# Will this change to a Trainium2 kernel pass its check?

The kernel runs 3 model parts in a row (siglip, confl, internlm) on the 8 cores of one Trainium2 chip. It is written with Tile and Bass and kept as a source tree under src/, which a build step joins into one file. The check builds it, runs it in the instruction-level simulator with the race detector on, and compares the outputs with a reference. The source before the change passes.

## The change

~~~diff
--- a/src/common/attn.py
+++ b/src/common/attn.py
@@ -1,5 +1,5 @@
 from concourse import mybir
-from src.common.order import aps, banks, sems
+from src.common.order import aps, banks, busy, sems
 OP, AF, AX = mybir.AluOpType, mybir.ActivationFunctionType, mybir.AxisListType
 def on_dve(i):
     return i + 1 - (i + 1) // 4
@@ -66,9 +66,10 @@
                 op = nc.vector.tensor_tensor(out, ps[lo:hi, :, 0:dh], part, OP.mult)
             op.then_inc(mo, 1)
     done = {
+        (pv, 2 * len(groups)): aps(PT, v, e.c.ones_b) + banks(e, 4, 5, 6, 7),
         (ss, 8): aps(*tensors["qk"]) + banks(e, 0, 1), (tt, 8): aps(P, e.c.ident_b) + banks(e, 2, 3), (mx, 8): aps(tensors["small"]) + banks(e, 0, 1),
         (pp, 8): aps(P, tensors["small"]) + banks(e, 0, 1), (ev, 6): aps(PT) + banks(e, 2, 3), (ea, 2): aps(PT) + banks(e, 2, 3),
-        (pv, 2 * len(groups)): aps(PT, v) + banks(e, 4, 5, 6, 7), (mo, 6 * len(groups)): aps(tensors["small"], *tensors["send"]) + banks(e, 4, 5, 6, 7),
+        (mo, 6 * len(groups)): aps(tensors["small"], *tensors["send"]) + banks(e, 4, 5, 6, 7),
         **tensors["fill"],
     }
     with e.tc.tile_critical(done=done):
@@ -82,6 +83,7 @@
             turn(i)
             if i + 2 < 8:
                 score(i + 2)
+                busy(e, 7, 2)
             if i >= 1 and (i - 1) % 4 == 3:
                 empty(i - 1)
             if i % 4 != 3:
--- a/src/common/exchange.py
+++ b/src/common/exchange.py
@@ -4,10 +4,10 @@
     def _sem(self):
         self.used += 1
         return self.cc.sems[self.used - 1]
-    def gather(self, every, mine):
+    def gather(self, every, mine, hold=False):
         sem = self._sem()
         inc = self.cc.remote_dma_broadcast_einops(every, mine, remote_sem=sem, repeat="R p f -> S p R f")
-        self.cc.wait_inc(sem, inc, acquire=[every])
+        self.cc.wait_inc(sem, inc, acquire=[every], block_collective=hold)
     def scatter(self, recv, send):
         sem = self._sem()
         inc = self.cc.remote_dma_broadcast_einops(
--- a/src/common/norm.py
+++ b/src/common/norm.py
@@ -5,15 +5,15 @@
     return row.unsqueeze(1).to_broadcast([128, K, W])
 def spread(cols, W):
     return cols.unsqueeze(2).to_broadcast([128, cols.shape[1], W])
-def ln_columns(e, x, xm, K, W, gain, bias, eps, outs, t, bank, used, after, spare=None):
+def ln_columns(e, x, xm, K, W, gain, bias, eps, outs, t, bank, used, after, spare=None, dve_only=False):
     nc, c, A = e.nc, e.c, e.A
     pe, dv, ac = sems(e, "pe", "dv", "ac")
     D, cut = K * 128, K // 2
     half = ((0, cut), (cut, K))
     cen, cb, sq, rs = t.cen[:, 0:K, 0:W], t.cb[:, 0:K, 0:W], t.sq[:, 0:K, 0:W], c.rs[:, 0:W]
     mean, var = A.f32(bank[0], W), A.f32(bank[1], W)
-    on_dve = [2, (K - cut + 1) // 2]
-    on_act = [cut - 2, K - cut - on_dve[1]]
+    on_dve = [cut, K - cut] if dve_only else [2, (K - cut + 1) // 2]
+    on_act = [cut - on_dve[0], K - cut - on_dve[1]]
     nd, na = 5 + sum(on_dve), 4 + sum(on_act)
     done = {
         (pe, 1): aps(c.ones_b, *used["x"]) + banks(e, bank[0]),
@@ -21,9 +21,12 @@
         (dv, 2): aps(*used["x"]) + banks(e, bank[0]),
         (dv, 4 + on_dve[0]): aps(*used["out"][0]), (dv, nd): aps(t.cen, t.cb, c.rs, *used["out"][1], *used["cols"]),
         (ac, 3): aps(t.sq, c.eps) + banks(e, bank[1]),
-        (ac, 3 + on_act[0]): aps(*used["out"][0]), (ac, na - 1): aps(t.cen, t.cb, c.rs, *used["out"][1], *used["cols"]),
         (ac, na): aps(c.scrap),
     }
+    done[(ac, 3)] += aps(t.cen, c.rs)
+    if not dve_only:
+        done[(ac, 3 + on_act[0])] = aps(*used["out"][0])
+        done[(ac, na - 1)] = aps(t.cb, *used["out"][1], *used["cols"])
     if spare is not None:
         done[(pe, 3)] = banks(e, spare)
     with e.tc.tile_critical(done=done):
@@ -53,7 +56,8 @@
             nc.vector.tensor_tensor(cb[:, a:b, :], cen[:, a:b, :], over(rs, b - a, W), OP.mult).then_inc(dv, 1)
             n += 1
             nc.vector.wait_ge(dv, n)
-            nc.scalar.wait_ge(dv, n)
+            if not dve_only:
+                nc.scalar.wait_ge(dv, n)
             for k in range(a, b):
                 o, g, bb = outs[i][:, k - a, :], gain[:, k : k + 1], bias[:, k : k + 1]
                 if k - a < on_dve[i]:
--- a/src/confl/conv.py
+++ b/src/confl/conv.py
@@ -25,8 +25,8 @@
                     for k in range(K):
                         h = (s.hw0, s.hw1)[k // 4][:, k % 4, :]
                         nc.tensor.matmul(ps[:, j, :], lhsT=(s.pw1a, s.pw1b)[k // 4][:, k % 4, m * 128 : (m + 1) * 128], rhs=h, start=k == 0, stop=False)
-                    pick = e.c.ident_b[0:16, m : m + 1].to_broadcast([16, WW])
-                    op = nc.tensor.matmul(ps[:, j, :], lhsT=s.rows2[0:16, :], rhs=pick, start=False, stop=True)
+                    pick = e.c.ident_b[:, m : m + 1].to_broadcast([128, WW])
+                    op = nc.tensor.matmul(ps[:, j, :], lhsT=s.rows2[:], rhs=pick, start=False, stop=True)
                 op.then_inc(pe, 1)
             sig = s.sig[:, 4 * g : 4 * g + 4, :]
             nc.scalar.wait_ge(pe, 2 * g + 1)
@@ -58,7 +58,7 @@
     nc, s = e.nc, e.cf
     nc.gpsimd.tensor_tensor(s.xb[:], s.xa[:, :, PAD : PAD + W], norm.spread(vec(s, "b_pw2"), W), OP.add)
     used = {"x": [s.cv, s.xm], "out": [[s.hn0], [s.hn1]], "cols": [s.cols]}
-    norm.ln_columns(e, s.cv, s.xm, K, W, vec(s, "g_dw"), vec(s, "b_dw"), 1, [s.hn0, s.hn1], s, [4, 5], used, AF.Silu, spare=6)
+    norm.ln_columns(e, s.cv, s.xm, K, W, vec(s, "g_dw"), vec(s, "b_dw"), 1, [s.hn0, s.hn1], s, [4, 5], used, AF.Silu, spare=6, dve_only=True)
     for i, hn in enumerate((s.hn0, s.hn1)):
         nc.scalar.activation(s.us[:, 4 * i : 4 * i + 4, :], hn[:], AF.Silu)
     used = {"src": [s.us], "x": [s.xb], "cols": [], "out": [s.xf], "copy": [s.xm]}
--- a/src/confl/load.py
+++ b/src/confl/load.py
@@ -7,6 +7,7 @@
 def rows(e):
     s, i = e.cf, e.ins
     e.stream.rows(s.rows, [(i["confl_" + n][:], 8, 128) for n in VEC])
+    e.nc.gpsimd.memset(s.rows2[:], 0.0)
     e.stream.rows(s.rows2, [(i["confl_" + n][:], r, 128) for n, r in VEC2])
     e.stream.load(s.rows3, [(s.rows3[0:120, :], i["confl_taps"].rearrange("j (k p) -> (j k) p", p=128))])
     e.stream.load(s.cst, [(s.cst[:, n, :, :], i["confl_" + c].rearrange("(t p) f -> p t f", p=128)) for n, c in enumerate(("cos", "sin"))])
--- a/src/confl/out.py
+++ b/src/confl/out.py
@@ -7,9 +7,13 @@
     s = e.cf
     used = {"x": [s.xf, s.xm], "out": [[s.yT], [s.yT]], "cols": [s.cols]}
     outs = [s.yT[:, 0:4, :], s.yT[:, 4:8, :]]
-    norm.ln_columns(e, s.xf, s.xm, K, W, vec(s, "g_out"), vec(s, "b_out"), 1, outs, s, [1, 2], used, AF.Exp)
+    norm.ln_columns(e, s.xf, s.xm, K, W, vec(s, "g_out"), vec(s, "b_out"), 1, outs, s, [1, 2], used, AF.Sqrt)
+    e.X.gather(s.zall[:], s.yT[:].rearrange("p k t -> p (k t)"), hold=True)
+def turned(e):
+    s = e.cf
     proj.back(e, s.yT, K, W, s.yn, [5], {"src": s.yT, "out": s.yn})
-    e.X.gather(s.yall[:], s.yn[:])
+def gather(e):
+    e.X.gather(e.cf.yall[:], e.cf.yn[:])
 def store(e):
     e.nc.sync.dma_start(out=e.outs[1].rearrange("(r p) f -> p r f", p=64), in_=e.cf.yall[:])
 
--- a/src/confl/plan.py
+++ b/src/confl/plan.py
@@ -62,8 +62,9 @@
     "cbw": (ACT + 23776, [128, K, WW], BF),
     "hw0": (ACT + 25024, [128, 4, WW], BF),
     "hw1": (ACT + 25664, [128, 4, WW], BF),
-    "yT": (ACT + 31744, [128, K, W], BF),
+    "yT": (ACT + 25600, [128, K, W], BF),
     "yn": (ACT + 48416, [64, 1024], BF),
-    "yall": (MID, [64, 8, 1024], BF),
+    "zall": (MID, [128, 8, K * W], BF),
+    "yall": (MID + 8192, [64, 8, 1024], BF),
 }
 
--- a/src/internlm/load.py
+++ b/src/internlm/load.py
@@ -1,19 +1,15 @@
+from src.common import consts
 from src.common.stream import blocks
-def gains(e):
-    s = e.il
-    e.stream.load(s.g16, [(s.g16[:, 8 * h : 8 * h + 8], e.ins["internlm_g_a"][1024 * h : 1024 * h + 1024].rearrange("(p j) -> p j", j=8)) for h in range(2)])
-    e.nc.gpsimd.tensor_copy(s.cols[:], s.g16[:])
+def rows(e):
+    e.stream.rows(e.il.rows, [(e.ins["internlm_g_a"][:], 16, 128)])
+def vectors(e):
+    consts.columns(e, 6, e.il.cols, e.il.rows, 16)
 def angles(e):
     s = e.il
     e.stream.whole(*[(t, e.ins["internlm_" + n][:, :].to_broadcast([128, 64])) for n, t in (("cos", s.cos), ("sin", s.sin))])
 def weights_qkv(e):
     s, i = e.il, e.ins
-    parts = []
-    for n, a, w in (("q", 0, 256), ("k", 256, 128), ("v", 384, 128)):
-        for half in range(2):
-            src = i["internlm_w_" + n][1024 * half : 1024 * half + 1024, :].rearrange("(p j) f -> p j f", j=8)
-            parts.append((s.wqkv[:, 8 * half : 8 * half + 8, a : a + w], src))
-    e.stream.load(s.wqkv, parts)
+    e.stream.load(s.wqkv, [(s.wqkv[:, :, a : a + w], blocks(i["internlm_w_" + n])) for n, a, w in (("q", 0, 256), ("k", 256, 128), ("v", 384, 128))])
 def weights_out(e):
     e.stream.whole((e.il.wo, blocks(e.ins["internlm_w_o"])))
 
--- a/src/internlm/plan.py
+++ b/src/internlm/plan.py
@@ -1,18 +1,16 @@
 from src.common.arena import ACT, BF, CONST, F32, KT, MID, W_A, W_B, W_C
-W_B_FREE = MID + 16384
 PLAN = {
-    "g16": (W_A + 49408, [128, 16], BF),
+    "rows": (MID + 11520, [128, 128], BF),
     "cols": (CONST + 5952, [128, 16], F32),
-    "cos": (W_A + 49152, [128, 64], BF),
-    "sin": (W_A + 49280, [128, 64], BF),
+    "cos": (CONST + 1824, [128, 64], BF),
+    "sin": (CONST + 1952, [128, 64], BF),
     "wqkv": (W_A + 32768, [128, 16, 512], BF),
     "wo": (W_C + 16384, [128, 16, 256], BF),
     **{f"KT{c}": (KT + 2048 * c, [128, 8, 128], BF) for c in range(16)},
     **{f"V{c}": (W_A + 8192 * c, [128, 32, 128], BF) for c in range(4)},
-    "xn": (ACT, [64, 2, 1024], BF),
+    "z": (ACT, [128, 8, 128], BF),
+    "sq": (ACT + 2048, [128, 8, 128], BF),
     "small": (ACT + 4096, [128, 128], F32),
-    "hT0": (ACT + 4608, [128, 4, 128], BF),
-    "hT1": (ACT + 5632, [128, 4, 128], BF),
     "qr": (ACT + 8704, [128, 3, 128], F32),
     "t1": (ACT + 10240, [128, 3, 128], F32),
     "t2": (ACT + 11776, [128, 3, 128], F32),
@@ -28,7 +26,7 @@
     "xres": (ACT + 22784, [128, 1024], BF),
     "y2": (ACT + 24832, [128, 256], BF),
     "yall": (W_B + 4096, [128, 8, 256], BF),
-    **{f"w{k}": (W_B_FREE + 1024 * k, [128, 512], BF) for k in range(8)},
-    "tmp": (W_B_FREE + 8192, [128, 2, 512], F32),
+    **{f"w{k}": (W_B + 8192 + 1024 * k, [128, 512], BF) for k in range(8)},
+    "tmp": (MID + 24576, [128, 2, 512], F32),
 }
 
--- a/src/internlm/qkv.py
+++ b/src/internlm/qkv.py
@@ -1,7 +1,6 @@
 from concourse import mybir
-from src.common.order import aps, banks, sems
-from src.internlm.config import EPS
-OP, AF = mybir.AluOpType, mybir.ActivationFunctionType
+from src.common.order import aps, banks, sems, table
+OP, AF, AX = mybir.AluOpType, mybir.ActivationFunctionType, mybir.AxisListType
 def merge(e, blocks):
     nc, s, (dv,) = e.nc, e.il, sems(e, "dv")
     n = len(blocks)
@@ -11,71 +10,57 @@
             nc.vector.tensor_scalar(tmp, s.wqkv[:, 8 + k, :], s.cols[:, 8 + k : 9 + k], None, op0=OP.mult).then_inc(dv, 1)
             nc.vector.wait_ge(dv, 2 * i + 1)
             nc.vector.scalar_tensor_tensor(s.w[k][:], s.wqkv[:, k, :], s.cols[:, k : k + 1], tmp, op0=OP.mult, op1=OP.add).then_inc(dv, 1)
-def norm(e):
-    nc, s, A, y1 = e.nc, e.il, e.A, e.cf.yall
-    pe, dv, ac, po = sems(e, "pe", "dv", "ac", "po")
-    ssq = s.small[0:64, 0:2]
-    xn = s.xn[:].rearrange("p r (f j) -> p r f j", j=8)
-    done = {
-        (ac, 2): aps(y1), (ac, 3): aps(s.hT1, *s.stats) + banks(e, 1), (dv, 3): aps(y1, *s.stats), (dv, 4): aps(s.hT0) + banks(e, 0),
-        (po, 1): aps(e.c.mhalf, *s.stats), (pe, 2): aps(s.xn, e.c.ident_b) + banks(e, 0, 1),
-    }
-    with e.tc.tile_critical(done=done):
-        for r in range(2):
-            nc.scalar.activation(s.xn[:, r, :], y1[:, 6 + r, :], AF.Square, accum_out=ssq[:, r : r + 1]).then_inc(ac, 1)
-        nc.vector.wait_ge(ac, 2)
-        nc.vector.tensor_scalar(ssq, ssq, 1.0 / 1024, EPS, op0=OP.mult, op1=OP.add).then_inc(dv, 1)
-        nc.gpsimd.wait_ge(dv, 1)
-        nc.gpsimd.tensor_tensor(ssq, ssq, e.c.mhalf[0:64, 0:2], OP.pow).then_inc(po, 1)
-        nc.vector.wait_ge(po, 1)
-        for r in range(2):
-            nc.vector.tensor_scalar(s.xn[:, r, :], y1[:, 6 + r, :], ssq[:, r : r + 1], None, op0=OP.mult).then_inc(dv, 1)
-        for i, hT in enumerate((s.hT0, s.hT1)):
-            ps = A.bf(i, 4, 2, 64)
-            for r in range(2):
-                nc.tensor.wait_ge(dv, 2 + r)
-                for k in range(4):
-                    op = nc.tensor.transpose(ps[:, k, r, :], xn[:, r, :, 4 * i + k], e.c.ident_b[0:64, 0:64])
-            op.then_inc(pe, 1)
-        nc.vector.wait_ge(pe, 1)
-        nc.vector.tensor_copy(s.hT0[:], A.bf(0, 4, 128)).then_inc(dv, 1)
-        nc.scalar.wait_ge(pe, 2)
-        nc.scalar.copy(s.hT1[:], A.bf(1, 4, 128)).then_inc(ac, 1)
 def residual(e):
     s = e.il
     for r in range(2):
         e.nc.sync.dma_start(out=s.xres[64 * r : 64 * r + 64, :], in_=e.cf.yall[:, 6 + r, :])
 def qkv(e):
-    nc, s, A = e.nc, e.il, e.A
+    nc, s, A, z = e.nc, e.il, e.A, e.cf.zall
     pe, dv, ac = sems(e, "pe", "dv", "ac")
-    new = s.small[:, 8:10]
+    new, rs = s.small[:, 8:10], s.small[:, 0:1]
     done = {
-        (pe, 3): aps(s.hT0, s.hT1, *s.w, s.qr, e.c.ident_f) + banks(e, 2, 3, 4), (ac, 1): aps(s.vb) + banks(e, 3),
-        (dv, 5): aps(s.qT, s.t2, s.cos, s.sin) + banks(e, 2, 4), (dv, 7): aps(s.qr, s.t1, *s.stats),
+        (pe, 4): aps(s.z, s.sq, *s.w, s.qr, e.c.ones_b, e.c.ident_f) + banks(e, 0, 1, 2, 3), (dv, 1): aps(z),
+        (ac, 3): aps(s.z, s.sq, s.vb, e.c.eps, *s.stats) + banks(e, 1, 2), (ac, 4): aps(e.c.scrap),
+        (dv, 7): aps(s.qT, s.t2, s.cos, s.sin) + banks(e, 0, 3), (dv, 9): aps(s.z, s.qr, s.t1, *s.stats),
     }
     with e.tc.tile_critical(done=done):
-        for bank, a, b in ((2, 0, 384), (3, 384, 512)):
+        nc.vector.tensor_copy(s.z[:].rearrange("p k (r t) -> p k r t", r=2), z[:, 6:8, :].rearrange("p r (k t) -> p k r t", k=8)).then_inc(dv, 1)
+        nc.scalar.wait_ge(dv, 1)
+        nc.scalar.activation(s.sq[:], s.z[:], AF.Square).then_inc(ac, 1)
+        nc.tensor.wait_ge(dv, 1)
+        for bank, a, b in ((0, 0, 384), (2, 0, 0), (1, 384, 512)):
+            if bank == 2:
+                nc.tensor.wait_ge(ac, 1)
             for k in range(8):
-                hT = (s.hT0, s.hT1)[k // 4][:, k % 4, :]
-                op = nc.tensor.matmul(A.f32(bank, b - a), lhsT=hT, rhs=s.w[k][:, a:b], start=k == 0, stop=k == 7)
+                if bank == 2:
+                    op = nc.tensor.matmul(A.f32(2, 1), lhsT=s.sq[:, k, :], rhs=e.c.ones_b[:, 0:1], start=k == 0, stop=k == 7)
+                else:
+                    op = nc.tensor.matmul(A.f32(bank, b - a), lhsT=s.z[:, k, :], rhs=s.w[k][:, a:b], start=k == 0, stop=k == 7)
             op.then_inc(pe, 1)
         nc.scalar.wait_ge(pe, 2)
-        nc.scalar.copy(s.vb[:], A.f32(3, 128)).then_inc(ac, 1)
-        raw = A.f32(2, 3, 2, 64)
+        nc.scalar.activation(rs, A.f32(2, 1), AF.Sqrt, bias=e.c.eps[:, 0:1], scale=1.0 / 1024).then_inc(ac, 1)
+        nc.vector.wait_ge(ac, 2)
+        nc.vector.reciprocal(rs, rs).then_inc(dv, 1)
+        nc.vector.wait_ge(dv, 2)
+        nc.scalar.wait_ge(dv, 2)
+        nc.scalar.wait_ge(pe, 3)
+        nc.scalar.activation(s.vb[:], A.f32(1, 128), AF.Copy, scale=rs).then_inc(ac, 1)
+        table(e, AF.Exp).then_inc(ac, 1)
+        raw = A.f32(0, 6, 64)
         t1, t2, qr = (x[:].rearrange("p n (c f) -> p n c f", c=2) for x in (s.t1, s.t2, s.qr))
-        nc.vector.wait_ge(pe, 1)
-        for t, tab in ((t1, s.cos), (t2, s.sin)):
-            nc.vector.tensor_tensor(t, raw, tab[:].unsqueeze(1).unsqueeze(1).to_broadcast([128, 3, 2, 64]), OP.mult).then_inc(dv, 1)
-        nc.vector.wait_ge(dv, 2)
+        for t, tab in ((s.t1, s.cos), (s.t2, s.sin)):
+            halves, six = t[:].rearrange("p n (c f) -> p (n c) f", c=2), tab[:].unsqueeze(1).to_broadcast([128, 6, 64])
+            nc.vector.scalar_tensor_tensor(halves, raw, rs, six, op0=OP.mult, op1=OP.mult).then_inc(dv, 1)
+        nc.vector.wait_ge(dv, 4)
         nc.vector.tensor_tensor(qr[:, :, 0, :], t1[:, :, 0, :], t2[:, :, 1, :], OP.subtract).then_inc(dv, 1)
         nc.vector.tensor_tensor(qr[:, :, 1, :], t1[:, :, 1, :], t2[:, :, 0, :], OP.add).then_inc(dv, 1)
-        nc.tensor.wait_ge(dv, 4)
+        nc.tensor.wait_ge(dv, 6)
         for g in range(2):
-            op = nc.tensor.transpose(A.f32(4, 2, 128)[:, g, :], s.qr[:, g, :], e.c.ident_f[:])
+            op = nc.tensor.transpose(A.f32(3, 2, 128)[:, g, :], s.qr[:, g, :], e.c.ident_f[:])
         op.then_inc(pe, 1)
-        nc.vector.wait_ge(pe, 3)
-        nc.vector.tensor_copy(s.qT[:], A.f32(4, 2, 128)).then_inc(dv, 1)
+        nc.vector.wait_ge(pe, 4)
+        nc.vector.tensor_copy(s.qT[:], A.f32(3, 2, 128)).then_inc(dv, 1)
         nc.vector.tensor_tensor(s.t1[:, 0:2, :], s.qr[:, 0:2, :], s.qr[:, 2:3, :].to_broadcast([128, 2, 128]), OP.mult).then_inc(dv, 1)
-        nc.vector.wait_ge(dv, 6)
-        nc.vector.tensor_reduce(new, s.t1[:, 0:2, :], axis=mybir.AxisListType.X, op=OP.add).then_inc(dv, 1)
+        nc.vector.wait_ge(dv, 8)
+        nc.vector.tensor_reduce(new, s.t1[:, 0:2, :], axis=AX.X, op=OP.add).then_inc(dv, 1)
 
--- a/src/main.py
+++ b/src/main.py
@@ -22,7 +22,7 @@
     e.A = Arena(nc)
     e.c, e.sg, e.cf = e.A.place_all(consts.PLAN), e.A.place_all(SG_PLAN, "sg_"), e.A.place_all(CF_PLAN, "cf_")
     e.il = e.A.place_all(IL_PLAN, "il_")
-    arrivals = [getattr(s, n) for s in (e.sg, e.cf) for n in ("mixr", "hall0", "hall1", "rall", "recv0", "recv1", "recv2", "yall")] + [e.cf.halo, e.il.mall, e.il.yall]
+    arrivals = [getattr(s, n) for s in (e.sg, e.cf) for n in ("mixr", "hall0", "hall1", "rall", "recv0", "recv1", "recv2", "yall")] + [e.cf.halo, e.cf.zall, e.il.mall, e.il.yall]
     e.il.KT, e.il.V = [getattr(e.il, f"KT{c}") for c in range(16)], [getattr(e.il, f"V{c}") for c in range(4)]
     e.il.w = [getattr(e.il, f"w{k}") for k in range(8)]
     e.il.stats = [e.il.small]
@@ -31,7 +31,7 @@
     e.stream = Stream(e)
     with tc.manual_schedule():
         consts.build(e)
-        with tc.collective(replica_groups=[list(range(8))], shared_outs=[t[:] for t in arrivals], sems=29) as cc:
+        with tc.collective(replica_groups=[list(range(8))], shared_outs=[t[:] for t in arrivals], sems=30) as cc:
             e.X = Exchange(cc)
             run(e)
 
--- a/src/schedule.py
+++ b/src/schedule.py
@@ -5,10 +5,12 @@
 from src.siglip import attn as sg_attn, ffn as sg_ffn, load as sg_load, norm_in, proj as sg_proj, qkv as sg_qkv
 def siglip(e):
     sg_load.first(e)
+    keep_warm(e, 5, 14)
     norm_in.norm_in(e)
     sg_load.vectors(e)
     sg_load.weights(e)
     cf_load.rows(e)
+    il_load.rows(e)
     consts.edges(e)
     cf_load.weights_ffn1(e)
     sg_qkv.qkv(e)
@@ -18,33 +20,36 @@
     keep_warm(e, 6, 3)
     sg_proj.project(e)
     cf_load.vectors(e)
+    il_load.vectors(e)
     cf_load.rotary(e)
     cf_ffn.prepare(e, "f1", e.cf.f1up, 6)
     e.stream.after(e.sg.hall1)
     cf_load.weights_qkv(e)
     cache.load_values(e, range(0, 2))
+    cf_load.diagonals(e, range(0, 1))
     sg_ffn.up(e)
-    cf_load.diagonals(e, range(0, 4))
+    cf_load.diagonals(e, range(1, 2))
     sg_ffn.down(e)
     cf_qkv.prepare(e)
     sg_ffn.total(e)
 def confl(e):
     cf_ffn.norm_first(e)
+    cf_load.diagonals(e, range(2, 5))
     keep_warm(e, 7, 6)
     e.stream.after(e.cf.hall1)
     cf_load.weights_out(e)
-    cf_load.weights_pw1(e, 0)
+    il_load.angles(e)
     cf_ffn.first(e)
-    cf_load.diagonals(e, range(4, 8))
+    cf_load.diagonals(e, range(5, 8))
     keep_warm(e, 6, 8)
     cf_ffn.total(e)
     cf_qkv.halo(e)
     cf_qkv.normed(e)
     keep_warm(e, 7, 8)
     e.stream.after(e.cf.hall1)
+    cf_load.weights_pw1(e, 0)
     cf_load.weights_pw1(e, 1)
     cf_load.weights_pw2(e)
-    cache.load_keys(e, range(0, 8))
     cf_qkv.qkv(e)
     cf_attn.attention(e)
     cf_proj.window(e)
@@ -52,37 +57,39 @@
     cf_proj.project(e)
     e.stream.after(e.cf.mixr)
     cf_load.weights_ffn2(e)
+    cache.load_keys(e, range(0, 8))
+    conv.gate(e)
+    il_load.weights_qkv(e)
     cache.load_keys(e, range(8, 16))
-    conv.gate(e)
-    cache.load_values(e, range(2, 4))
-    il_load.gains(e)
-    il_load.angles(e)
-    il_load.weights_qkv(e)
     cf_ffn.prepare(e, "f2", e.cf.f2up, 0)
     conv.taps(e)
     conv.finish(e)
     e.pid_dve = e.nc.vector.partition_id()
     cf_ffn.norm_second(e)
     cache.turn_keys(e, range(0, 3))
+    e.stream.after(e.cf.hall1)
+    cache.load_values(e, range(2, 4))
     cf_ffn.second(e)
     cache.turn_keys(e, range(3, 7))
     il_qkv.merge(e, range(0, 4))
     cf_ffn.total(e)
-    il_load.weights_out(e)
     cf_out.output(e)
+    cf_out.turned(e)
     sg_ffn.turned(e)
-    cache.turn_keys(e, range(7, 13))
+    cache.turn_keys(e, range(7, 12))
     il_qkv.merge(e, range(4, 8))
 def internlm(e):
-    il_qkv.norm(e)
+    e.stream.after(e.cf.zall)
+    il_load.weights_out(e)
+    il_qkv.qkv(e)
+    cf_out.gather(e)
     sg_ffn.gather(e)
+    cache.turn_keys(e, range(12, 16))
+    il_attn.scores(e)
+    il_attn.mix(e)
     il_qkv.residual(e)
     cf_out.store(e)
     sg_ffn.store(e)
-    il_qkv.qkv(e)
-    cache.turn_keys(e, range(13, 16))
-    il_attn.scores(e)
-    il_attn.mix(e)
     il_out.output(e)
 def run(e):
     siglip(e)
~~~

## Review

The diff places the tile rows of internlm at MID + 11520, zall at MID, yall at MID + 8192, and tmp at MID + 24576, and moves cos and sin to CONST. Which tiles of the other plans lie on MID, and where do the region bases start?

~~~text
$ grep -rnE '\bMID\b|^(ACT|CONST|KT|W_A|W_B|W_C|MID)|CONST \+' src
src/internlm/plan.py:1:from src.common.arena import ACT, BF, CONST, F32, KT, MID, W_A, W_B, W_C
src/internlm/plan.py:2:W_B_FREE = MID + 16384
src/internlm/plan.py:5:    "cols": (CONST + 5952, [128, 16], F32),
src/common/arena.py:6:CONST = 0
src/common/arena.py:7:W_A = 6144
src/common/arena.py:8:W_B = 55872
src/common/arena.py:9:W_C = 72256
src/common/arena.py:10:KT = 96832
src/common/arena.py:11:MID = 129600
src/common/arena.py:12:ACT = 160320
src/common/consts.py:6:    "ident_b": (CONST + 0, [128, 128], BF),
src/common/consts.py:7:    "ident_f": (CONST + 256, [128, 128], F32),
src/common/consts.py:8:    "ones_f": (CONST + 768, [128, 128], F32),
src/common/consts.py:9:    "ones_b": (CONST + 1280, [128, 128], BF),
src/common/consts.py:10:    "edge": (CONST + 1536, [128, 2], F32),
src/common/consts.py:11:    "rotT": (CONST + 1568, [128, 128], BF),
src/common/consts.py:12:    "rs": (CONST + 2112, [128, 80], F32),
src/common/consts.py:13:    "mhalf": (CONST + 5632, [128, 4], F32),
src/common/consts.py:14:    "eps": (CONST + 6048, [128, 2], F32),
src/common/consts.py:15:    "scrap": (CONST + 6080, [128, 2], F32),
src/confl/plan.py:1:from src.common.arena import ACT, BF, CONST, F32, MID, W_A, W_B, W_C
src/confl/plan.py:4:    "rows": (MID + 8448, [128, 128], BF),
src/confl/plan.py:6:    "rows3": (MID + 8704, [128, 128], BF),
src/confl/plan.py:7:    "cst": (MID + 8960, [128, 2, 4, 32], BF),
src/confl/plan.py:8:    "rep": (MID + 9472, [128, 2, 4, 128], BF),
src/confl/plan.py:9:    "cols": (CONST + 2432, [128, 128], F32),
src/confl/plan.py:10:    "cols2": (CONST + 2944, [128, 36], F32),
src/confl/plan.py:11:    "b16": (CONST + 5664, [128, 128], BF),
src/confl/plan.py:12:    "taps": (CONST + 3104, [128, 120], F32),
src/confl/plan.py:13:    "cos": (CONST + 3584, [128, 512], BF),
src/confl/plan.py:14:    "sin": (CONST + 4608, [128, 512], BF),
src/confl/plan.py:24:    **{f"diag{k}": (MID + 3840 * k, [128, 15, 128], BF) for k in range(8)},
src/confl/plan.py:67:    "yall": (MID, [64, 8, 1024], BF),
src/siglip/plan.py:1:from src.common.arena import ACT, BF, CONST, F32, MID, W_A, W_B
src/siglip/plan.py:4:    "rows": (MID + 8192, [128, 128], BF),
src/siglip/plan.py:5:    "cols": (CONST + 1824, [128, 72], F32),
src/siglip/plan.py:6:    "b16": (CONST + 5920, [128, 9], BF),
~~~

The bases are printed: MID 129600, ACT 160320, CONST 0, and the siglip tile cols holds CONST + 1824 to + 2112, where the diff now puts cos and sin of internlm. Which other siglip tiles share bytes with rows, cos, sin, z, zall and the moved weights?

~~~text
$ cat -n src/siglip/plan.py | sed -n '1,60p'
1	from src.common.arena import ACT, BF, CONST, F32, MID, W_A, W_B
2	from src.siglip.config import K, W
3	PLAN = {
4	    "rows": (MID + 8192, [128, 128], BF),
5	    "cols": (CONST + 1824, [128, 72], F32),
6	    "b16": (CONST + 5920, [128, 9], BF),
7	    "wqkv": (W_A, [128, K, 432], BF),
8	    "wo": (W_A + 7776, [128, K, 1152], BF),
9	    "wup": (W_A + 28512, [128, K, 538], BF),
10	    "wdown": (W_A + 38208, [128, 5, 1152], BF),
11	    **{f"xin{t}": (ACT + 2304 * t, [128, 1152], BF) for t in range(4)},
12	    "xn": (ACT + 9216, [128, 4, 1152], BF),
13	    "hT": (ACT + 18432, [128, K, 512], BF),
14	    "qk": (ACT + 27648, [128, 4, 512], BF),
15	    "v": (ACT + 31744, [128, 4, 2, 73], BF),
16	    "P": (ACT + 32928, [128, 3, 512], BF),
17	    "PT": (ACT + 36000, [128, 2, 4, 512], BF),
18	    "small": (ACT + 44192, [128, 80], F32),
19	    "mixs": (ACT + 44512, [64, 8, 144], BF),
20	    "mixr": (ACT + 46816, [64, 8, 144], BF),
21	    "xo": (ACT + 49120, [64, 1152], BF),
22	    "mixT": (ACT, [128, K, W], BF),
23	    "x1": (ACT + 1152, [128, K, W], F32),
24	    "xb": (ACT + 3456, [128, K, W], F32),
25	    "rall": (ACT + 5760, [128, 8, W], F32),
26	    "sq": (ACT + 8064, [128, K, W], BF),
27	    "hall0": (ACT + 9216, [128, 8, 4 * W], BF),
28	    "hall1": (ACT + 13312, [128, 8, 5 * W], BF),
29	    "h0": (ACT + 18432, [128, 4, W], BF),
30	    "h1": (ACT + 18944, [128, 5, W], BF),
31	    **{f"hid{m}": (ACT + 19584 + 1024 * m, [128, 512], BF) for m in range(5)},
32	    "xm": (ACT + 24704, [128, K, W], BF),
33	    **{f"send{i}": (ACT + 27648 + 3072 * i, [128, 8, 192], BF) for i in range(3)},
34	    **{f"recv{i}": (ACT + 36864 + 3072 * i, [128, 8, 192], BF) for i in range(3)},
35	    "yT": (ACT + 47264, [128, K, W], BF),
36	    "yn": (W_B, [64, 1152], BF),
37	    "yall": (ACT + 28672, [64, 8, 1152], BF),
38	}
~~~

The grep gave siglip cols at CONST + 1824, and the schedule hunks call sg_ffn.total before il_load.angles but sg_ffn.turned and sg_ffn.gather much later. Which of the functions in that module read siglip cols or tiles on ACT?

~~~text
$ cat -n src/siglip/ffn.py | sed -n '1,60p'
1	from concourse import mybir
2	from src.common import ffn as f
3	from src.common import fold, proj
4	from src.siglip.config import FF, K, W
5	AF = mybir.ActivationFunctionType
6	def prepare(e):
7	    s = e.sg
8	    e.nc.vector.tensor_copy(s.b16[:], s.cols[:, 36:45])
9	    up = s.cols[:, 63:68]
10	    fold.fold(e, s.wup, K, [(0, FF, up, 1.0, up)], s.cols[:, 27:36], s.b16, 5, {"b16": s.b16, "cols": [s.cols]})
11	def up(e):
12	    s = e.sg
13	    hid = [s.hid0, s.hid1, s.hid2, s.hid3, s.hid4]
14	    f.up(e, [s.hall0, s.hall1], s.rall, K, s.wup, FF, s.cols[:, 63:68], AF.Gelu_apprx_tanh, hid, [s.cols])
15	def down(e):
16	    s = e.sg
17	    hid, recv = [s.hid0, s.hid1, s.hid2, s.hid3, s.hid4], [s.recv0, s.recv1, s.recv2]
18	    f.down(e, hid, FF, s.wdown, [s.send0, s.send1, s.send2], recv)
19	def total(e):
20	    s = e.sg
21	    f.total(e, [s.recv0, s.recv1, s.recv2], 1.0, s.xb, [s.yT], [s.xb])
22	def turned(e):
23	    s = e.sg
24	    proj.back(e, s.yT, K, W, s.yn, [5, 6], {"src": s.yT, "out": s.yn})
25	def gather(e):
26	    e.X.gather(e.sg.yall[:], e.sg.yn[:])
27	def store(e):
28	    e.nc.sync.dma_start(out=e.outs[0].rearrange("(r p) f -> p r f", p=64), in_=e.sg.yall[:])
~~~

Region bases are known from the arena lines; the diff moves yT to ACT + 25600, adds zall and shifts yall on MID. Which confl tiles overlap ACT + 25600 to + 26624, MID to + 24576, and rows2?

~~~text
$ cat -n src/confl/plan.py | sed -n '1,70p'
1	from src.common.arena import ACT, BF, CONST, F32, MID, W_A, W_B, W_C
2	from src.confl.config import K, W, WW
3	PLAN = {
4	    "rows": (MID + 8448, [128, 128], BF),
5	    "rows2": (W_C + 22528, [128, 128], BF),
6	    "rows3": (MID + 8704, [128, 128], BF),
7	    "cst": (MID + 8960, [128, 2, 4, 32], BF),
8	    "rep": (MID + 9472, [128, 2, 4, 128], BF),
9	    "cols": (CONST + 2432, [128, 128], F32),
10	    "cols2": (CONST + 2944, [128, 36], F32),
11	    "b16": (CONST + 5664, [128, 128], BF),
12	    "taps": (CONST + 3104, [128, 120], F32),
13	    "cos": (CONST + 3584, [128, 512], BF),
14	    "sin": (CONST + 4608, [128, 512], BF),
15	    "f1up": (W_B, [128, K, 512], BF),
16	    "f1down": (W_B + 8192, [128, 4, 1024], BF),
17	    "wqkv": (W_C, [128, K, 384], BF),
18	    "wo": (W_C + 6144, [128, K, 1024], BF),
19	    "pw1a": (W_A + 16384, [128, 4, 2048], BF),
20	    "pw1b": (W_A + 32768, [128, 4, 2048], BF),
21	    "pw2": (W_B, [128, K, 1024], BF),
22	    "f2up": (W_C, [128, K, 512], BF),
23	    "f2down": (W_C + 8192, [128, 4, 1024], BF),
24	    **{f"diag{k}": (MID + 3840 * k, [128, 15, 128], BF) for k in range(8)},
25	    "xf": (ACT, [128, K, W], F32),
26	    "xb": (ACT + 2048, [128, K, W], F32),
27	    "cen": (ACT + 4096, [128, K, WW], F32),
28	    "sq": (ACT + 6592, [128, K, WW], BF),
29	    "h0": (ACT + 7840, [128, 4, W], BF),
30	    "h1": (ACT + 8352, [128, 4, W], BF),
31	    "hall0": (ACT + 9216, [128, 8, 4 * W], BF),
32	    "hall1": (ACT + 13312, [128, 8, 4 * W], BF),
33	    **{f"hid{m}": (ACT + 22528 + 1024 * m, [128, 512], BF) for m in range(4)},
34	    "rall": (ACT + 18432, [128, 8, W], F32),
35	    "xm": (ACT + 50464 - 32, [128, K, W], BF),
36	    "cb": (ACT + 51456, [128, K, W], BF),
37	    **{f"send{i}": (ACT + 27648 + 3072 * i, [128, 8, 192 if i < 2 else 128], BF) for i in range(3)},
38	    **{f"recv{i}": (ACT + 36864 + 3072 * i, [128, 8, 192 if i < 2 else 128], BF) for i in range(3)},
39	    "hs": (ACT + 17408, [128, K, 14], F32),
40	    "halo": (ACT + 22528, [128, 10, K, 14], F32),
41	    "qraw": (ACT + 27648, [128, 2, 512], BF),
42	    "qk": (ACT + 29696, [128, 2, 512], BF),
43	    "t1": (ACT + 31744, [128, 2, 512], BF),
44	    "t2": (ACT + 36864, [128, 2, 512], BF),
45	    "v": (ACT + 40960, [128, 4, 2, 65], BF),
46	    "P": (ACT + 17856, [128, 3, 512], BF),
47	    "small": (ACT + 20928, [128, 64], F32),
48	    "PT": (ACT + 31744, [128, 2, 4, 526], BF),
49	    "mixs": (ACT + 42016, [78, 8, 128], BF),
50	    "vT": (ACT + 44064, [128, 512], BF),
51	    "mixr": (ACT + 45088, [78, 8, 128], BF),
52	    "mixT": (ACT + 21184, [128, K, WW], BF),
53	    "xw": (ACT + 31744, [128, K, WW], F32),
54	    "xa": (ACT + 34240, [128, K, WW], F32),
55	    "sig": (ACT + 36736, [128, K, WW], F32),
56	    "u": (ACT + 39232, [128, K, WW], BF),
57	    "cv": (ACT + 27648, [128, K, W], F32),
58	    "hn0": (ACT + 29696, [128, 4, W], BF),
59	    "hn1": (ACT + 30208, [128, 4, W], BF),
60	    "us": (ACT + 40480, [128, K, W], BF),
61	    "xaw": (ACT + 22528, [128, K, WW], BF),
62	    "cbw": (ACT + 23776, [128, K, WW], BF),
63	    "hw0": (ACT + 25024, [128, 4, WW], BF),
64	    "hw1": (ACT + 25664, [128, 4, WW], BF),
65	    "yT": (ACT + 31744, [128, K, W], BF),
66	    "yn": (ACT + 48416, [64, 1024], BF),
67	    "yall": (MID, [64, 8, 1024], BF),
68	}
~~~

Siglip yall spans ACT + 28672 to + 47104 (8 times 1152 times 2), yT ends at ACT + 48416, and confl hid3 shares ACT + 25600 with the moved yT. Hazards: arrivals in yall, zall and siglip yall, lost waits in ln_columns, busy on bank 7, stream order. Which internlm tiles lie in those ranges?

~~~text
$ cat -n src/internlm/plan.py | sed -n '1,40p'
1	from src.common.arena import ACT, BF, CONST, F32, KT, MID, W_A, W_B, W_C
2	W_B_FREE = MID + 16384
3	PLAN = {
4	    "g16": (W_A + 49408, [128, 16], BF),
5	    "cols": (CONST + 5952, [128, 16], F32),
6	    "cos": (W_A + 49152, [128, 64], BF),
7	    "sin": (W_A + 49280, [128, 64], BF),
8	    "wqkv": (W_A + 32768, [128, 16, 512], BF),
9	    "wo": (W_C + 16384, [128, 16, 256], BF),
10	    **{f"KT{c}": (KT + 2048 * c, [128, 8, 128], BF) for c in range(16)},
11	    **{f"V{c}": (W_A + 8192 * c, [128, 32, 128], BF) for c in range(4)},
12	    "xn": (ACT, [64, 2, 1024], BF),
13	    "small": (ACT + 4096, [128, 128], F32),
14	    "hT0": (ACT + 4608, [128, 4, 128], BF),
15	    "hT1": (ACT + 5632, [128, 4, 128], BF),
16	    "qr": (ACT + 8704, [128, 3, 128], F32),
17	    "t1": (ACT + 10240, [128, 3, 128], F32),
18	    "t2": (ACT + 11776, [128, 3, 128], F32),
19	    "vb": (ACT + 13824, [128, 128], BF),
20	    "qT": (ACT + 14080, [128, 2, 128], BF),
21	    "st": (ACT + 14592, [128, 2, 128], F32),
22	    "pf": (ACT + 15616, [128, 2, 128], F32),
23	    "pb": (ACT + 16640, [128, 2, 128], BF),
24	    "PT": (ACT + 17152, [128, 2, 128], BF),
25	    "pdiag": (ACT + 17664, [128, 2, 128], BF),
26	    "mixT": (ACT + 18176, [128, 256], BF),
27	    "mall": (ACT + 18688, [128, 8, 256], BF),
28	    "xres": (ACT + 22784, [128, 1024], BF),
29	    "y2": (ACT + 24832, [128, 256], BF),
30	    "yall": (W_B + 4096, [128, 8, 256], BF),
31	    **{f"w{k}": (W_B_FREE + 1024 * k, [128, 512], BF) for k in range(8)},
32	    "tmp": (W_B_FREE + 8192, [128, 2, 512], F32),
33	}
~~~

Internlm tiles on ACT end at + 25344, so none lies in siglip yall (+ 28672 to + 47104) or the moved yT; w0 to w7 start at W_B + 8192, behind siglip yn. Next, the attn.py hunk: when are the pv matmuls of bank 7 live, compared with busy(e, 7, 2)?

~~~text
$ cat -n src/common/attn.py | sed -n '8,87p'
8	    ss, tt, mx, pp, ev, ea, pv, mo = sems(e, "ss", "tt", "mx", "pp", "ev", "ea", "pv", "mo")
9	    fl = fill.sem
10	    width = windows[0][4]
11	    groups = sorted({w[0] for w in windows})
12	    per = len(windows) // len(groups)
13	    def score(i):
14	        h, t = divmod(i, 4)
15	        if i >= 2:
16	            nc.tensor.wait_ge(pp, i - 1)
17	        nc.tensor.matmul(A.f32(i % 2, 512), lhsT=q[h][:, t * 128 : (t + 1) * 128], rhs=k[h], start=True, stop=True).then_inc(ss, 1)
18	    def exponent(i):
19	        nc.vector.wait_ge(ss, i + 1)
20	        nc.vector.tensor_reduce(nm[:, i : i + 1], A.f32(i % 2, 512), axis=AX.X, op=OP.max, negate=True).then_inc(mx, 1)
21	        nc.scalar.wait_ge(mx, i + 1)
22	        if i >= 3:
23	            nc.scalar.wait_ge(tt, i - 2)
24	        nc.scalar.activation(P[:, i % 3, :], A.f32(i % 2, 512), AF.Exp, bias=nm[:, i : i + 1]).then_inc(pp, 1)
25	    def turn(i):
26	        nc.tensor.wait_ge(pp, i + 1)
27	        if i >= 2:
28	            nc.tensor.wait_ge(ev, on_dve(i - 2))
29	            nc.tensor.wait_ge(ea, (i - 1) // 4)
30	        pt = A.bf(2 + i % 2, 4, 128)
31	        for kt in range(4):
32	            op = nc.tensor.transpose(pt[:, kt, :], P[:, i % 3, kt * 128 : (kt + 1) * 128], e.c.ident_b[:])
33	        op.then_inc(tt, 1)
34	    def empty(i):
35	        h, t = divmod(i, 4)
36	        dst, src = PT[:, h, :, pad + t * 128 : pad + (t + 1) * 128], A.bf(2 + i % 2, 4, 128)
37	        if i % 4 == 3:
38	            nc.scalar.wait_ge(tt, i + 1)
39	            nc.scalar.copy(dst, src).then_inc(ea, 1)
40	        else:
41	            nc.vector.wait_ge(tt, i + 1)
42	            nc.vector.tensor_copy(dst, src).then_inc(ev, 1)
43	    def mix(h):
44	        nc.tensor.wait_ge(ev, on_dve(4 * h + 3))
45	        nc.tensor.wait_ge(ea, h + 1)
46	        nc.tensor.wait_ge(fl, fill.v_ready)
47	        for n, (bank, part, parts, first, w) in enumerate(windows):
48	            ps = A.f32(bank + len(groups) * h, parts, dh + 1)[0:w, part, :]
49	            for kt in range(4):
50	                op = nc.tensor.matmul(ps, lhsT=PT[:, h, kt, first : first + w], rhs=v[:, kt, h, :], start=kt == 0, stop=kt == 3)
51	            if (n + 1) % per == 0:
52	                op.then_inc(pv, 1)
53	    def finish(h):
54	        for n, bank in enumerate(groups):
55	            g = len(groups) * h + n
56	            parts = windows[n * per][2]
57	            ps, d = A.f32(bank + len(groups) * h, parts, dh + 1)[0:width], den[0:width, g * per : (g + 1) * per]
58	            nc.vector.wait_ge(pv, g + 1)
59	            nc.vector.tensor_scalar(d, ps[:, :, dh], 0.5, None, op0=OP.max).then_inc(mo, 1)
60	            nc.vector.wait_ge(mo, 3 * g + 1)
61	            nc.vector.reciprocal(d, d).then_inc(mo, 1)
62	            nc.vector.wait_ge(mo, 3 * g + 2)
63	            rows = send(h, n)
64	            for j, (lo, hi, out) in enumerate(rows):
65	                part = d[lo:hi].unsqueeze(2).to_broadcast([hi - lo, per, dh])
66	                op = nc.vector.tensor_tensor(out, ps[lo:hi, :, 0:dh], part, OP.mult)
67	            op.then_inc(mo, 1)
68	    done = {
69	        (ss, 8): aps(*tensors["qk"]) + banks(e, 0, 1), (tt, 8): aps(P, e.c.ident_b) + banks(e, 2, 3), (mx, 8): aps(tensors["small"]) + banks(e, 0, 1),
70	        (pp, 8): aps(P, tensors["small"]) + banks(e, 0, 1), (ev, 6): aps(PT) + banks(e, 2, 3), (ea, 2): aps(PT) + banks(e, 2, 3),
71	        (pv, 2 * len(groups)): aps(PT, v) + banks(e, 4, 5, 6, 7), (mo, 6 * len(groups)): aps(tensors["small"], *tensors["send"]) + banks(e, 4, 5, 6, 7),
72	        **tensors["fill"],
73	    }
74	    with e.tc.tile_critical(done=done):
75	        score(0)
76	        score(1)
77	        exponent(0)
78	        for i in range(8):
79	            fill(i)
80	            if i + 1 < 8:
81	                exponent(i + 1)
82	            turn(i)
83	            if i + 2 < 8:
84	                score(i + 2)
85	            if i >= 1 and (i - 1) % 4 == 3:
86	                empty(i - 1)
87	            if i % 4 != 3:
~~~

The attention lines hold the pv side; the diff also imports busy, calls table and keep_warm, and lengthens done. What do these helpers in order.py emit, on which operands, and with which semaphores?

~~~text
$ grep -rnE '.*' src/common/order.py
1:from concourse import mybir
2:AF = mybir.ActivationFunctionType
3:SEMS = {
4:    "pe": "PE", "ss": "PE scores", "tt": "PE turned", "pv": "PE mixes", "fp": "PE fill",
5:    "dv": "DVE", "mx": "DVE maxima", "ev": "DVE evacuations", "mo": "DVE mixes",
6:    "ac": "ACT", "pp": "ACT exponentials", "ea": "ACT evacuations", "fe": "ACT fill",
7:    "po": "Pool",
8:}
9:def allocate(e):
10:    e.sem = {n: e.tc.alloc_semaphore(n) for n in SEMS}
11:def sems(e, *names):
12:    return [e.sem[n] for n in names]
13:def table(e, func):
14:    return e.nc.scalar.activation(e.c.scrap[:, 1:2], e.c.scrap[:, 0:1], func)
15:def busy(e, bank, n):
16:    ones = e.c.ones_b
17:    for _ in range(n):
18:        op = e.nc.tensor.matmul(e.A.f32(bank, 512), lhsT=ones[:], rhs=ones[:, 0:1].to_broadcast([128, 512]), start=True, stop=True)
19:    return op
20:def keep_warm(e, bank, n):
21:    pe = e.sem["pe"]
22:    with e.tc.tile_critical(done={(pe, 1): [e.c.ones_b[:], *banks(e, bank)]}):
23:        busy(e, bank, n).then_inc(pe, 1)
24:def aps(*tensors):
25:    return [t[:] for t in tensors]
26:def banks(e, *numbers):
27:    return [e.A.bank[b][:] for b in numbers]
~~~

The diff moves cen and rs of ln_columns from the entry (ac, na - 1) to count 3 of ac; cb stays in that entry, which is now made only without dve_only. Which ac instruction is the last reader or writer of cen, cb, rs and the columns, and which counts does each dv wait reach with dve_only?

~~~text
$ cat -n src/common/norm.py | sed -n '8,80p'
8	def ln_columns(e, x, xm, K, W, gain, bias, eps, outs, t, bank, used, after, spare=None):
9	    nc, c, A = e.nc, e.c, e.A
10	    pe, dv, ac = sems(e, "pe", "dv", "ac")
11	    D, cut = K * 128, K // 2
12	    half = ((0, cut), (cut, K))
13	    cen, cb, sq, rs = t.cen[:, 0:K, 0:W], t.cb[:, 0:K, 0:W], t.sq[:, 0:K, 0:W], c.rs[:, 0:W]
14	    mean, var = A.f32(bank[0], W), A.f32(bank[1], W)
15	    on_dve = [2, (K - cut + 1) // 2]
16	    on_act = [cut - 2, K - cut - on_dve[1]]
17	    nd, na = 5 + sum(on_dve), 4 + sum(on_act)
18	    done = {
19	        (pe, 1): aps(c.ones_b, *used["x"]) + banks(e, bank[0]),
20	        (pe, 2): aps(t.sq, c.ones_b) + banks(e, bank[1]),
21	        (dv, 2): aps(*used["x"]) + banks(e, bank[0]),
22	        (dv, 4 + on_dve[0]): aps(*used["out"][0]), (dv, nd): aps(t.cen, t.cb, c.rs, *used["out"][1], *used["cols"]),
23	        (ac, 3): aps(t.sq, c.eps) + banks(e, bank[1]),
24	        (ac, 3 + on_act[0]): aps(*used["out"][0]), (ac, na - 1): aps(t.cen, t.cb, c.rs, *used["out"][1], *used["cols"]),
25	        (ac, na): aps(c.scrap),
26	    }
27	    if spare is not None:
28	        done[(pe, 3)] = banks(e, spare)
29	    with e.tc.tile_critical(done=done):
30	        for k in range(K):
31	            op = nc.tensor.matmul(mean, lhsT=c.ones_b[:], rhs=xm[:, k, :], start=k == 0, stop=k == K - 1)
32	        op.then_inc(pe, 1)
33	        if spare is not None:
34	            busy(e, spare, 4)
35	        nc.vector.wait_ge(pe, 1)
36	        for i, (a, b) in enumerate(half):
37	            nc.vector.scalar_tensor_tensor(cen[:, a:b, :], over(mean, b - a, W), -1.0 / D, x[:, a:b, :], op0=OP.mult, op1=OP.add).then_inc(dv, 1)
38	            nc.scalar.wait_ge(dv, i + 1)
39	            nc.scalar.activation(sq[:, a:b, :], cen[:, a:b, :], AF.Square).then_inc(ac, 1)
40	            nc.tensor.wait_ge(ac, i + 1)
41	            for k in range(a, b):
42	                op = nc.tensor.matmul(var, lhsT=c.ones_b[:], rhs=sq[:, k, :], start=k == 0, stop=k == K - 1)
43	        op.then_inc(pe, 1)
44	        if spare is not None:
45	            busy(e, spare, 8).then_inc(pe, 1)
46	        nc.scalar.wait_ge(pe, 2)
47	        nc.scalar.activation(rs, var, AF.Sqrt, bias=c.eps[:, eps : eps + 1], scale=1.0 / D).then_inc(ac, 1)
48	        nc.vector.wait_ge(ac, 3)
49	        nc.vector.reciprocal(rs, rs).then_inc(dv, 1)
50	        n, m = 3, 3
51	        for i, (a, b) in enumerate(half):
52	            nc.vector.wait_ge(dv, 3)
53	            nc.vector.tensor_tensor(cb[:, a:b, :], cen[:, a:b, :], over(rs, b - a, W), OP.mult).then_inc(dv, 1)
54	            n += 1
55	            nc.vector.wait_ge(dv, n)
56	            nc.scalar.wait_ge(dv, n)
57	            for k in range(a, b):
58	                o, g, bb = outs[i][:, k - a, :], gain[:, k : k + 1], bias[:, k : k + 1]
59	                if k - a < on_dve[i]:
60	                    nc.vector.tensor_scalar(o, cb[:, k, :], g, bb, op0=OP.mult, op1=OP.add).then_inc(dv, 1)
61	                else:
62	                    nc.scalar.activation(o, cb[:, k, :], AF.Identity, bias=bb, scale=g).then_inc(ac, 1)
63	            n += on_dve[i]
64	        table(e, after).then_inc(ac, 1)
65	def center(e, x, xm, K, W, eps, outs, sq, bank, used, after):
66	    nc, c, A = e.nc, e.c, e.A
67	    pe, dv, ac = sems(e, "pe", "dv", "ac")
68	    D, cut = K * 128, K // 2
69	    mean, var = A.f32(bank[0], W), A.f32(bank[1], W)
70	    done = {
71	        (pe, 1): aps(c.ones_b, *used["x"]) + banks(e, bank[0]), (pe, 2): aps(used["sq"], c.ones_b) + banks(e, bank[1]),
72	        (dv, 1): aps(outs[0]), (dv, 2): aps(outs[1], *used["x"]) + banks(e, bank[0]), (dv, 3): aps(c.rs),
73	        (ac, 3): aps(used["sq"], c.eps, c.rs, *outs) + banks(e, bank[1]), (ac, 4): aps(c.scrap),
74	    }
75	    with e.tc.tile_critical(done=done):
76	        for k in range(K):
77	            op = nc.tensor.matmul(mean, lhsT=c.ones_b[:], rhs=xm[:, k, :], start=k == 0, stop=k == K - 1)
78	        op.then_inc(pe, 1)
79	        nc.vector.wait_ge(pe, 1)
80	        for i, (a, b) in enumerate(((0, cut), (cut, K))):
~~~

With dve_only the lines give nd = 13: two centring steps, one reciprocal, two products, eight outputs, so (dv, 13) covers cen, cb and rs. The attention loop writes bank 7 in busy for i 0 to 5. Do fills or windows of the callers use bank 7 in that span?

~~~text
$ grep -rnE 'A\.(f32|bf)\((6|7|bank|b|4|5)|windows|Fill|v_ready|AF\.Copy|, 7[],)]|bank =|sg_|fill\(' src
src/main.py:23:    e.c, e.sg, e.cf = e.A.place_all(consts.PLAN), e.A.place_all(SG_PLAN, "sg_"), e.A.place_all(CF_PLAN, "cf_")
src/schedule.py:5:from src.siglip import attn as sg_attn, ffn as sg_ffn, load as sg_load, norm_in, proj as sg_proj, qkv as sg_qkv
src/schedule.py:7:    sg_load.first(e)
src/schedule.py:9:    sg_load.vectors(e)
src/schedule.py:10:    sg_load.weights(e)
src/schedule.py:14:    sg_qkv.qkv(e)
src/schedule.py:15:    sg_attn.attention(e)
src/schedule.py:16:    sg_proj.residual_in(e)
src/schedule.py:17:    sg_ffn.prepare(e)
src/schedule.py:19:    sg_proj.project(e)
src/schedule.py:26:    sg_ffn.up(e)
src/schedule.py:28:    sg_ffn.down(e)
src/schedule.py:30:    sg_ffn.total(e)
src/schedule.py:33:    keep_warm(e, 7, 6)
src/schedule.py:43:    keep_warm(e, 7, 8)
src/schedule.py:51:    keep_warm(e, 7, 6)
src/schedule.py:68:    cache.turn_keys(e, range(3, 7))
src/schedule.py:73:    sg_ffn.turned(e)
src/schedule.py:78:    sg_ffn.gather(e)
src/schedule.py:81:    sg_ffn.store(e)
src/internlm/attn.py:10:    ps, turned = A.f32(5, 2, B), A.f32(6, 2, B)
src/internlm/attn.py:41:        nc.vector.wait_ge(dv, 7)
src/internlm/attn.py:52:    pt, ps = A.bf(7, 2, B), A.f32(0, 2, B)
src/internlm/attn.py:54:        (pe, 2): aps(s.pb, s.vb, s.pdiag, s.PT, *s.V, e.c.ident_b) + banks(e, 0, 7), (dv, 1): aps(s.PT) + banks(e, 7), (ac, 1): aps(s.mixT) + banks(e, 0),
src/internlm/cache.py:11:        kt, bank = e.il.KT[c], 6 + c % 2
src/internlm/cache.py:14:            ps = A.bf(bank, 8, 128)
src/internlm/qkv.py:54:        (dv, 5): aps(s.qT, s.t2, s.cos, s.sin) + banks(e, 2, 4), (dv, 7): aps(s.qr, s.t1, *s.stats),
src/internlm/qkv.py:60:                op = nc.tensor.matmul(A.f32(bank, b - a), lhsT=hT, rhs=s.w[k][:, a:b], start=k == 0, stop=k == 7)
src/internlm/qkv.py:74:            op = nc.tensor.transpose(A.f32(4, 2, 128)[:, g, :], s.qr[:, g, :], e.c.ident_f[:])
src/internlm/qkv.py:77:        nc.vector.tensor_copy(s.qT[:], A.f32(4, 2, 128)).then_inc(dv, 1)
src/common/proj.py:20:                ps = A.bf(bank[i], b - a, W)
src/common/proj.py:27:            ps = A.f32(bank[n0 + g], size, W)
src/common/proj.py:40:        ps = A.bf(bank + k0 // 8, n, W)
src/common/proj.py:51:            ps = A.bf(bank[g], n, 128)[0:W]
src/common/norm.py:14:    mean, var = A.f32(bank[0], W), A.f32(bank[1], W)
src/common/norm.py:69:    mean, var = A.f32(bank[0], W), A.f32(bank[1], W)
src/common/arena.py:22:        self.bank = [nc.alloc_psum_tensor(f"bank{i}", [128, 512], F32) for i in range(8)]
src/common/order.py:18:        op = e.nc.tensor.matmul(e.A.f32(bank, 512), lhsT=ones[:], rhs=ones[:, 0:1].to_broadcast([128, 512]), start=True, stop=True)
src/common/attn.py:6:def attention(e, name, q, k, v, P, PT, nm, den, send, dh, pad, windows, fill, tensors):
src/common/attn.py:10:    width = windows[0][4]
(86 lines in all)
~~~

That list is cut at 40 of 86 lines; it shows no fill bank, so bank 7 of the attention fill stays open. The zall gather passes block_collective=True before siglip yall can be sent. What does the library do with that argument, and what is its default?

~~~text
$ grep -rnE 'block_collective|def wait_inc|def remote_dma_broadcast_einops' lib/concourse
(library or docs, not printed)
~~~

The grep points to tile.py 727-806: wait_inc has block_collective False by default, and with True Pool executes the wait; open_sends.py 656 also names it. What exactly holds later sends until zall has arrived?

~~~text
$ cat -n lib/concourse/tile.py | sed -n '728,807p'
(library or docs, not printed)
~~~

Lines 746-749 and 771-773 of tile.py answer it: with True, Pool issues no later send of this collective before zall is complete, so siglip yall is held. The busy calls stay open. Which banks do the fill and windows of both attention callers name, and does AF.Copy appear elsewhere?

~~~text
$ grep -rnE '\bfp\b|\bfl\b|\bfill\b|v_ready|windows|% 2, 512|[4-7], 512|AF\.Copy' src
src/internlm/plan.py:8:    "wqkv": (W_A + 32768, [128, 16, 512], BF),
src/internlm/qkv.py:57:        for bank, a, b in ((2, 0, 384), (3, 384, 512)):
src/common/order.py:4:    "pe": "PE", "ss": "PE scores", "tt": "PE turned", "pv": "PE mixes", "fp": "PE fill",
src/common/order.py:6:    "ac": "ACT", "pp": "ACT exponentials", "ea": "ACT evacuations", "fe": "ACT fill",
src/common/attn.py:6:def attention(e, name, q, k, v, P, PT, nm, den, send, dh, pad, windows, fill, tensors):
src/common/attn.py:9:    fl = fill.sem
src/common/attn.py:10:    width = windows[0][4]
src/common/attn.py:11:    groups = sorted({w[0] for w in windows})
src/common/attn.py:12:    per = len(windows) // len(groups)
src/common/attn.py:17:        nc.tensor.matmul(A.f32(i % 2, 512), lhsT=q[h][:, t * 128 : (t + 1) * 128], rhs=k[h], start=True, stop=True).then_inc(ss, 1)
src/common/attn.py:20:        nc.vector.tensor_reduce(nm[:, i : i + 1], A.f32(i % 2, 512), axis=AX.X, op=OP.max, negate=True).then_inc(mx, 1)
src/common/attn.py:24:        nc.scalar.activation(P[:, i % 3, :], A.f32(i % 2, 512), AF.Exp, bias=nm[:, i : i + 1]).then_inc(pp, 1)
src/common/attn.py:46:        nc.tensor.wait_ge(fl, fill.v_ready)
src/common/attn.py:47:        for n, (bank, part, parts, first, w) in enumerate(windows):
src/common/attn.py:56:            parts = windows[n * per][2]
src/common/attn.py:72:        **tensors["fill"],
src/common/attn.py:79:            fill(i)
src/common/consts.py:22:        c.ident_f[:], c.ones_f[:], pattern=[[-1, 128]], compare_op=OP.is_equal, fill=0.0, base=0, channel_multiplier=1
src/confl/config.py:1:D, K, DH, FF = 1024, 8, 64, 512
src/confl/attn.py:5:    v_ready = 1
src/confl/attn.py:8:        self.pe, self.sem = sems(e, "fp", "fe")
src/confl/attn.py:25:    fill = Fill(e)
src/confl/attn.py:28:    windows = [(4 + w // 4, w % 4, 4, 64 * w, WW) for w in range(8)]
src/confl/attn.py:31:        "fill": {(fill.pe, 1): aps(s.vT, e.c.ident_b) + banks(e, 5), (fill.sem, 1): aps(s.v) + banks(e, 5)},
src/confl/attn.py:33:    attn.attention(e, "cf_attn", q, k, s.v, s.P, s.PT, s.small[:, 0:8], s.small[:, 16:32], send, DH, PAD, windows, fill, tensors)
src/siglip/attn.py:7:    v_ready = 5
src/siglip/attn.py:10:        self.pe, self.sem = sems(e, "fp", "fe")
src/siglip/attn.py:14:            ps = A.f32(4, 512)[0:DH]
src/siglip/attn.py:38:    fill = Fill(e)
src/siglip/attn.py:42:    windows = [(6, t, 4, 128 * t, 128) for t in range(4)]
src/siglip/attn.py:45:        "fill": {(fill.pe, 3): aps(s.wqkv, s.hT) + banks(e, 4, 5, 6), (fill.sem, 5): aps(s.qk, s.v, s.cols) + banks(e, 4, 5, 6)},
src/siglip/attn.py:47:    attn.attention(e, "sg_attn", q, k, s.v, s.P, s.PT, s.small[:, 60:68], s.small[:, 70:78], send, DH, 0, windows, fill, tensors)
src/siglip/plan.py:14:    "qk": (ACT + 27648, [128, 4, 512], BF),
src/siglip/plan.py:17:    "PT": (ACT + 36000, [128, 2, 4, 512], BF),
~~~

The last grep showed siglip windows on bank 6 (bank 7 for h = 1) with fill banks 4, 5, 6, and confl windows on 4 to 7 with fill bank 5; it showed no AF.Copy elsewhere in src. Does the changed kernel pass the build, the race detector and the comparison?

## Verdict

1. The diff sends confl yT directly into zall, moves memory and loads, feeds the norm of internlm from zall, and adds PE fillers.
2. Siglip yall occupies ACT + 28672 to + 47104 (src/siglip/plan.py:37) and is sent after the zall wait. With block_collective=True, Pool issues no later send of this collective before zall arrives (tile.py:746-749). The internlm tiles end at + 25344, the moved yT at + 26624, siglip yT starts at + 47264, so none is hit. This risk weighs most and is closed.
3. zall ends at MID + 8192, yall at + 24576, tmp starts there; w0 starts at W_B + 8192, after siglip yn and internlm yall. The new rows tile shares diag3, which is now loaded after the columns are read.
4. In attn.py, busy runs for i 0 to 5. Bank 7 is used by mix(1), which needs turns 4 to 7; the fills name banks 4, 5, 6 and 5. pv follows on PE, so its count covers ones_b.
5. In ln_columns, the ACT uses of cen and rs are complete by ac 3; with dve_only, nd is 2 + 1 + 2 + 8 = 13, which covers the outputs and cols.
6. In qkv, counts pe 4, dv 9 and ac 4 match the increments, and each read waits for its writer. Both weight halves use the same feature order.
7. Open: the stream order, rows2 in the done list of gate, and AF.Copy with a tensor scale. Each is likely harmless.

Forecast: passes.

## The check

~~~text
tile_stack_siglip_confl_internlm.py: 36 modules, 1505 lines
Relative error of output 0 in the simulator: 3.685e-03
Relative error of output 1 in the simulator: 5.438e-03
Relative error of output 2 in the simulator: 6.663e-03
1 passed
~~~

## What the pass rests on

The changed kernel passed, with relative errors of 3.685e-03, 5.438e-03 and 6.663e-03. The executed zall wait is the order that the verdict weighed most. The earlier grep pointed to open_sends.py 656: what does that check demand, and would it object at the build without hold=True?

~~~text
$ cat -n lib/concourse/open_sends.py | sed -n '600,670p'
(library or docs, not printed)
~~~

Lines 649-660 of that file concern resets of descriptor rings when a send counts on its own local_sem; these lines name no demand for hold=True on arrivals. The schedule hunk calls e.stream.after(e.cf.zall) ahead of both gathers: on which engine does that put a wait?

~~~text
$ grep -rnE '.*' src/common/stream.py
1:RINGS = {"sp": 16, "act": 12}
2:class Stream:
3:    def __init__(self, e):
4:        self.e = e
5:        self.queue = {"sp": e.nc.sync, "act": e.nc.scalar}
6:        self.ring = {q: [e.tc.alloc_semaphore(f"load_{q}{i}") for i in range(n)] for q, n in RINGS.items()}
7:        self.turn = dict.fromkeys(RINGS, 0)
8:    def load(self, tile, parts, queue="sp"):
9:        sem = self.ring[queue][self.turn[queue] % RINGS[queue]]
10:        self.turn[queue] += 1
11:        with self.e.tc.tile_critical(done={(sem, 16 * len(parts)): [tile[:]]}):
12:            for out, src in parts:
13:                self.queue[queue].dma_start(out=out, in_=src).then_inc(sem, 16)
14:    def whole(self, *items):
15:        for tile, src in items:
16:            self.load(tile, [(tile[:], src)])
17:    def rows(self, rows, parts, queue="sp"):
18:        at, items = 0, []
19:        for vec, n, w in parts:
20:            items.append((rows[at : at + n, 0:w], vec.rearrange("(a b) -> a b", b=w)))
21:            at += n
22:        self.load(rows, items, queue)
23:    def after(self, tile):
24:        sync = self.e.nc.sync
25:        sync.keepalive_nop([sync.lower_ap(tile[:])])
26:def blocks(ap):
27:    return ap.rearrange("(k p) f -> p k f", p=128)
~~~

Lines 23-25 of stream.py answer it: the wait for zall stands on the sync queue, not on Pool, so it does not order the later sends. Without hold=True on the zall gather, does any other order keep the sends into yall and siglip yall behind the peers' last reads?

In src/confl/out.py, hold=True makes Pool wait for zall before it issues the gathers into confl yall and siglip yall. A peer's yT arrives only after that peer has read recv0 to recv2, which siglip yall (ACT + 28672 to + 47104) overlaps. Without the wait, a core that has turned its own yn can send siglip yn while a slower peer is not known to have finished those reads. No ordered release then stands between the peer's reads of recv and the remote write, and the race detector should report it.

~~~diff
--- a/src/confl/out.py
+++ b/src/confl/out.py
@@ -8,7 +8,7 @@
     used = {"x": [s.xf, s.xm], "out": [[s.yT], [s.yT]], "cols": [s.cols]}
     outs = [s.yT[:, 0:4, :], s.yT[:, 4:8, :]]
     norm.ln_columns(e, s.xf, s.xm, K, W, vec(s, "g_out"), vec(s, "b_out"), 1, outs, s, [1, 2], used, AF.Sqrt)
-    e.X.gather(s.zall[:], s.yT[:].rearrange("p k t -> p (k t)"), hold=True)
+    e.X.gather(s.zall[:], s.yT[:].rearrange("p k t -> p (k t)"))
 def turned(e):
     s = e.cf
     proj.back(e, s.yT, K, W, s.yn, [5], {"src": s.yT, "out": s.yn})
~~~

Data race: the race detector likely reports RaceCondition between a remote write into siglip yall and a peer's earlier access to confl tiles in ACT + 28672 to + 47104, such as recv.

~~~text
tile_stack_siglip_confl_internlm.py: 36 modules, 1505 lines
E   concourse.bass_interp.WorkerRaceCondition: Worker process crashed during simulation: 1 (exit code 1), 2 (exit code 1), 3 (exit code 1), 4 (exit code 1), 5 (exit code 1), 6 (exit code 1), 7 (exit code 1), 8 (exit code 1)
E   Worker 1 raised bass_rust.RaceCondition: Multi-core race on timed_kernel/sg_yall_148: prior op issued by core 0, current op issued by core 3 (detected on core 0)
E   WRITE(timed_kernel/sg_yall_148) without proper synchronization with prior op READ(timed_kernel/cf_recv0_195) which is core 0 PE instruction #1482, but this WRITE is only synchronized with core 0 PE instructions through #1449.
E   Prior Instruction I-3237 :  PE Matmult wait:S[DMAHOSTGEN2_88]>=96 out=[dt.float32@bank3_set:[[512, 128], [1, 192]]] in=[dt.bfloat16@timed_kernel/cf_recv0_195_set:[[1536, 128], [1, 192]], dt.bfloat16@timed_kernel/ident_b_94_set:[[128, 128], [1, 128]]] start_tensor_calc=True stop_tensor_calc=False tile_size=(128, 128) tile_position=(0, 0)  layer=timed_kernel
E   Current Instruction I-3515 :  PL RemoteDMABroadcastHostgenTriggerAnt wait:S[SP_sequencer_88]>=4 out=[dt.bfloat16@timed_kernel/sg_yall_148_set:[[9216, 64], [1, 9216]]] in=[dt.bfloat16@timed_kernel/sg_yn_147_set:[[1152, 64], [1, 1152]]] contiguous_bytes=2304 remote_sem=169 remote_sem_name=collective_26_88 local_sem_update=SyncUpdate(sync_type='semaphore', id=179, ant_name='DMAHOSTGEN3_88', update_mode='sem-add-imm', update_value=16, update_reg=None) src_stride_d=0 src_stride_i=262144 src_stride_j=0 dst_stride_s=2304 dst_stride_i=262144 dst_stride_j=0 dim_i=64 dim_j=1 dst_shared=False cce=0 cce_dtype=0 replica_group_size=8 port_peer_only=False  layer=timed_kernel
E   Prior READ AP: PhysicalAccessPattern(ap=[[1536, 128], [1, 192]], offset=0, dtype=dt.bfloat16, dynamic_ap_info=None, memref='timed_kernel/cf_recv0_195', memsetref='timed_kernel/cf_recv0_195_set', shape_register=None, bass_ap=None)
E   Current WRITE AP: PhysicalAccessPattern(ap=[[9216, 64], [1, 1152]], offset=3456, dtype=dt.bfloat16, dynamic_ap_info=None, memref='timed_kernel/sg_yall_148', memsetref='timed_kernel/sg_yall_148_set', shape_register=None, bass_ap=None)
E   Shadow view of prior READ:975
E   Shadow view of current WRITE:2385
E   Prior Instruction Traceback:
E     File "test_sim_stack_siglip_confl_internlm.py", line 1161, in test_tile_stack_siglip_confl_internlm
E       _rtest()
E     File "test_sim_stack_siglip_confl_internlm.py", line 867, in test_tile_stack_siglip_confl_internlm
E       _ret = tile_stack_siglip_confl_internlm_kernel(tc, ins, outs)
E     File "src/main.py:36, in tile_stack_siglip_confl_internlm_kernel
E       schedule__run(e)
E     File "src/schedule.py:96, in schedule__run
E       schedule__confl(e)
E     File "src/schedule.py:75, in schedule__confl
E       confl_ffn__total(e)
E     File "src/confl/ffn.py:28, in confl_ffn__total
E       common_ffn__total(e, [s.recv0, s.recv1, s.recv2], 0.5, s.xb, [s.xm, s.xf], [s.xb])
E     File "src/common/ffn.py:66, in common_ffn__total
E       op = nc.tensor.matmul(A.f32(bank[i], size * 64), lhsT=c.ident_b[:], rhs=piece[:, r, :], start=r == 0, stop=r == 7)
E   Current Instruction Traceback:
E     File "test_sim_stack_siglip_confl_internlm.py", line 1161, in test_tile_stack_siglip_confl_internlm
E       _rtest()
E     File "test_sim_stack_siglip_confl_internlm.py", line 867, in test_tile_stack_siglip_confl_internlm
E       _ret = tile_stack_siglip_confl_internlm_kernel(tc, ins, outs)
E     File "src/main.py:36, in tile_stack_siglip_confl_internlm_kernel
E       schedule__run(e)
E     File "src/schedule.py:97, in schedule__run
E       schedule__internlm(e)
E     File "src/schedule.py:86, in schedule__internlm
E       siglip_ffn__gather(e)
E     File "src/siglip/ffn.py:26, in siglip_ffn__gather
E       e.X.gather(e.sg.yall[:], e.sg.yn[:])
E     File "src/common/exchange.py:9, in gather
E       inc = self.cc.remote_dma_broadcast_einops(every, mine, remote_sem=sem, repeat="R p f -> S p R f")
E     File "concourse/tile.py", line 989, in remote_dma_broadcast_einops
E     File "concourse/bass.py", line 830, in remote_dma_broadcast_einops
E   (The other workers' errors are in this exception's `raised`, and on stderr.)
1 failed
~~~

## Why

In src/confl/out.py, hold=True makes the zall wait execute on Pool; by the docstring of wait_inc in lib/concourse/tile.py, this collective's later sends are then not issued before the count is reached. A peer sends its part of zall after its reads of confl recv0 to recv2, which siglip yall overlaps on ACT. The kernel passed with this wait; with hold=True alone removed, worker 1 raised RaceCondition: core 3's write into sg_yall was not ordered behind core 0's PE read of cf_recv0. The runs do not isolate the diff's other parts.

The siglip gather raced with a peer's recv0 read once that wait was gone; in both passing versions Pool first stood behind data that peers send after those reads: zall, or, before the change, confl yall through the pow of the internlm norm.

Read before the verdict: src/siglip/plan.py:1-60, src/siglip/ffn.py:1-60, src/confl/plan.py:1-70, src/internlm/plan.py:1-40, src/common/attn.py:8-87, src/common/norm.py:8-80, lib/concourse/tile.py:728-807.
